# Will this change to a Trainium2 kernel pass its check?

The kernel runs 3 model parts in a row (eva02, sana, gemma270) on the 8 cores of one Trainium2 chip. It is written with Tile and Bass and kept as a source tree under src/, which a build step joins into one file. The check builds it, runs it in the instruction-level simulator with the race detector on, and compares the outputs with a reference. The source before the change passes.

## The change

~~~diff
--- a/src/common/stream.py
+++ b/src/common/stream.py
@@ -1,4 +1,5 @@
 from src.common.arena import BF16, SLOTS, SLOT
+DEPTH = 2
 class Load:
     def __init__(self, shape, parts):
         self.shape, self.parts = shape, parts
@@ -40,6 +41,8 @@
                 lane, count = self.credit[n - SLOTS]
                 if lane is not None:
                     self.nc.sync.wait_ge(lane.sem, count)
+            if n > DEPTH:
+                self.nc.sync.wait_ge(self.filled[(n - DEPTH) % SLOTS], self.target[n - DEPTH])
             view = self.view(n)
             for pick, src in self.loads[n].parts:
                 self.nc.sync.dma_start(out=pick(view), in_=src).then_inc(self.filled[n % SLOTS], 16)
~~~

## Review

The change adds to src/common/stream.py a wait on the sync queue for the filled semaphore of load n minus DEPTH before load n is started, for n above DEPTH. How are filled, target and credit set in this file, and which of its methods call the one that starts the loads?

~~~text
$ cat -n src/common/stream.py | sed -n '1,80p'
1	from src.common.arena import BF16, SLOTS, SLOT
2	class Load:
3	    def __init__(self, shape, parts):
4	        self.shape, self.parts = shape, parts
5	class Stream:
6	    def __init__(self, tc, arena):
7	        self.nc, self.arena = tc.nc, arena
8	        self.filled = [tc.alloc_semaphore(f"filled{i}") for i in range(SLOTS)]
9	        self.level = [0] * SLOTS
10	        self.slots = [arena.place(f"slot{i}", [128, SLOT // 2], BF16, "ring", i * SLOT) for i in range(SLOTS)]
11	        self.fences = {}
12	        self.loads, self.issued, self.taken, self.credit, self.target = [], 0, 0, {}, {}
13	    def add(self, loads):
14	        self.loads += loads
15	    def fence(self, name):
16	        self.fences[name] = len(self.loads)
17	    def lift(self, name, s, lane, count):
18	        del self.fences[name]
19	        self.pump(s, after=(lane, count))
20	    def slot(self, n):
21	        return self.slots[n % SLOTS]
22	    def view(self, n):
23	        shape = self.loads[n].shape
24	        size = 1
25	        for d in shape:
26	            size *= d
27	        flat = self.slot(n)[:, 0:size]
28	        if len(shape) == 1:
29	            return flat
30	        names = " ".join("abc"[:len(shape)])
31	        return flat.rearrange(f"p ({names}) -> p {names}", **dict(zip("abc", shape)))
32	    def pump(self, s, upto=None, after=None):
33	        if after:
34	            self.nc.sync.wait_ge(after[0].sem, after[1])
35	        while self.issued < min([upto or len(self.loads), len(self.loads), *self.fences.values()]):
36	            n = self.issued
37	            if n >= SLOTS:
38	                if n - SLOTS not in self.credit:
39	                    return
40	                lane, count = self.credit[n - SLOTS]
41	                if lane is not None:
42	                    self.nc.sync.wait_ge(lane.sem, count)
43	            view = self.view(n)
44	            for pick, src in self.loads[n].parts:
45	                self.nc.sync.dma_start(out=pick(view), in_=src).then_inc(self.filled[n % SLOTS], 16)
46	                self.level[n % SLOTS] += 16
47	            self.target[n] = self.level[n % SLOTS]
48	            s.hold(s.pe, max(s.pe.n, 1), self.slot(n))
49	            self.issued += 1
50	    def peek(self, n):
51	        return self.view(n)
52	    def landed(self, n):
53	        return self.filled[n % SLOTS], self.target[n]
54	    def take(self, s):
55	        n = self.taken
56	        self.taken += 1
57	        s.pe.wait_dma(self.filled[n % SLOTS], self.target[n])
58	        s.late.append((self.slot(n), lambda: n in self.credit))
59	        return n, self.view(n)
60	    def give(self, s, n, count):
61	        self.credit[n] = (s.pe, count)
62	        s.hold(s.pe, count, self.slot(n))
63	        self.pump(s)
64	    def settle(self):
65	        self.credit = {n: (None, 0) for n in self.credit}
66	def by_rows(src, k0, k1, pick=lambda v: v, cols=None, step=1):
67	    src = src[:, :] if cols is None else src[:, cols]
68	    out = []
69	    for k in range(k0, k1, step):
70	        n = min(step, k1 - k)
71	        part = src[k * 128:(k + n) * 128, :].rearrange("(k p) c -> p k c", k=n)
72	        out.append((lambda v, a=k - k0, b=k - k0 + n: pick(v)[:, a:b], part))
73	    return out
~~~

The read showed one semaphore per slot, target set to the level after the last part, and pump called from lift and give; SLOTS and outside callers were not shown. Candidate hazards: a filled semaphore reset or reused, a sync queue that now blocks, a scheduler reordering the wait. Where do SLOTS, filled, pump, lift, settle, landed and semaphore clears occur in src/?

~~~text
$ grep -rnE 'SLOTS|DEPTH|filled|pump\(|\.lift\(|settle|landed|clear|\.fence\(|sem_dec|reset|alloc_semaphore' src
src/sana/layer.py:11:    env.stream.lift("states", s, s.pe, s.pe.n)
src/sana/layer.py:29:    env.stream.settle()
src/sana/layer.py:34:    env.stream.settle()
src/sana/layer.py:53:    env.stream.settle()
src/sana/layer.py:69:    env.stream.settle()
src/schedule.py:20:    st.fence("stats")
src/schedule.py:26:    st.fence("states")
src/common/rowbias.py:6:        self.landed = tc.alloc_semaphore(name)
src/common/rowbias.py:11:            queue.dma_start(out=self.tile[p:p + 1, at:at + n], in_=vec[:].unsqueeze(0)).then_inc(self.landed, 16)
src/common/rowbias.py:13:        s.pe.wait_dma(self.landed, 16 * len(self.entries))
src/common/arena.py:3:SLOT, SLOTS = 7168, 14
src/common/arena.py:4:SIZES = {"consts": 6656, "rows": 5120, "cache": 34816, "land": 19520, "work": 46272, "ring": SLOTS * SLOT}
src/common/stream.py:1:from src.common.arena import BF16, SLOTS, SLOT
src/common/stream.py:8:        self.filled = [tc.alloc_semaphore(f"filled{i}") for i in range(SLOTS)]
src/common/stream.py:9:        self.level = [0] * SLOTS
src/common/stream.py:10:        self.slots = [arena.place(f"slot{i}", [128, SLOT // 2], BF16, "ring", i * SLOT) for i in range(SLOTS)]
src/common/stream.py:19:        self.pump(s, after=(lane, count))
src/common/stream.py:21:        return self.slots[n % SLOTS]
src/common/stream.py:32:    def pump(self, s, upto=None, after=None):
src/common/stream.py:37:            if n >= SLOTS:
src/common/stream.py:38:                if n - SLOTS not in self.credit:
src/common/stream.py:40:                lane, count = self.credit[n - SLOTS]
src/common/stream.py:45:                self.nc.sync.dma_start(out=pick(view), in_=src).then_inc(self.filled[n % SLOTS], 16)
src/common/stream.py:46:                self.level[n % SLOTS] += 16
src/common/stream.py:47:            self.target[n] = self.level[n % SLOTS]
src/common/stream.py:52:    def landed(self, n):
src/common/stream.py:53:        return self.filled[n % SLOTS], self.target[n]
src/common/stream.py:57:        s.pe.wait_dma(self.filled[n % SLOTS], self.target[n])
src/common/stream.py:63:        self.pump(s)
src/common/stream.py:64:    def settle(self):
src/common/lanes.py:39:        self.sets = [[tc.alloc_semaphore(f"{e}{i}") for e in ("pe", "act", "dve", "pool")] for i in range(2)]
src/common/consts.py:19:        self.landed = tc.alloc_semaphore("tables")
src/common/consts.py:21:        queue.dma_start(out=self.full[:], in_=self.nc.inline_tensor(tables(), name="tables")[:, :, :]).then_inc(self.landed, 16)
src/common/consts.py:34:        s.dve.wait_dma(self.landed, 16)
src/common/vectors.py:11:        self.landed, self.total = tc.alloc_semaphore(name), 0
src/common/vectors.py:12:    def load(self, s, queue, clear):
src/common/vectors.py:13:        if clear:
src/common/vectors.py:19:                queue.dma_start(out=self.rows[at:at + full, :], in_=vec[0:full * 128].rearrange("(k p) -> k p", p=128)).then_inc(self.landed, 16)
src/common/vectors.py:22:                queue.dma_start(out=self.rows[at + full:at + full + 1, 0:vec.shape[0] % 128], in_=vec[full * 128:].unsqueeze(0)).then_inc(self.landed, 16)
src/common/vectors.py:25:        s.pe.wait_dma(self.landed, self.total)
(51 lines in all)
~~~

The search showed SLOTS is 14, slots sit at distinct ring offsets, and settle and lift in src/sana/layer.py. The read of src/common/stream.py showed that the sync queue issues both the waits in pump and the transfers; what else runs on that queue was not shown. Which lines of src/ use nc.sync, and which other engines issue waits or transfers?

~~~text
$ grep -rnE 'sync\b|dma_start|wait_ge|wait_dma' src
src/common/rowbias.py:11:            queue.dma_start(out=self.tile[p:p + 1, at:at + n], in_=vec[:].unsqueeze(0)).then_inc(self.landed, 16)
src/common/rowbias.py:13:        s.pe.wait_dma(self.landed, 16 * len(self.entries))
src/common/outputs.py:12:            nc.gpsimd.dma_start(out=self.out[0:128, :], in_=self.tile[:, 0:self.width])
src/common/outputs.py:13:            nc.gpsimd.dma_start(out=self.out[128:1024, :], in_=self.rows[128:1024, :])
src/common/stream.py:34:            self.nc.sync.wait_ge(after[0].sem, after[1])
src/common/stream.py:42:                    self.nc.sync.wait_ge(lane.sem, count)
src/common/stream.py:45:                self.nc.sync.dma_start(out=pick(view), in_=src).then_inc(self.filled[n % SLOTS], 16)
src/common/stream.py:57:        s.pe.wait_dma(self.filled[n % SLOTS], self.target[n])
src/common/lanes.py:12:            self.eng.wait_ge(other.sem, n)
src/common/lanes.py:13:    def wait_dma(self, sem, n):
src/common/lanes.py:14:        self.eng.wait_ge(sem, n)
src/common/consts.py:21:        queue.dma_start(out=self.full[:], in_=self.nc.inline_tensor(tables(), name="tables")[:, :, :]).then_inc(self.landed, 16)
src/common/consts.py:34:        s.dve.wait_dma(self.landed, 16)
src/common/vectors.py:14:            queue.wait_ge(s.dve.sem, s.dve.sig(self.nc.vector.memset(self.rows[:], 0.0)))
src/common/vectors.py:19:                queue.dma_start(out=self.rows[at:at + full, :], in_=vec[0:full * 128].rearrange("(k p) -> k p", p=128)).then_inc(self.landed, 16)
src/common/vectors.py:22:                queue.dma_start(out=self.rows[at + full:at + full + 1, 0:vec.shape[0] % 128], in_=vec[full * 128:].unsqueeze(0)).then_inc(self.landed, 16)
src/common/vectors.py:25:        s.pe.wait_dma(self.landed, self.total)
src/gemma270/layer.py:28:    env.nc.sync.dma_start(out=out[:, :], in_=t["out_g"][0:16, :])
src/gemma270/cache.py:4:    nc.sync.wait_ge(lane.sem, n)
src/gemma270/cache.py:6:        nc.sync.dma_start(out=t["V"][:, b], in_=env.ins["gemma270_v_past"][b, 0].rearrange("(p t) e -> p t e", p=128)).then_inc(env.sem("values"), 16)
src/eva02/own_norm.py:7:    x = lambda q, i: q.dma_start(out=t["x4"][:, i], in_=g("x")[i * 128:i * 128 + 128, :]).then_inc(env.sem(f"x{i}"), 16)
src/eva02/own_norm.py:9:    x(nc.sync, 0)
src/eva02/own_norm.py:20:            nc.gpsimd.dma_start(out=t["angles"][:, i, half * 4:half * 4 + 4], in_=src).then_inc(env.sem("angles"), 16)
src/eva02/own_norm.py:21:    x(nc.sync, 3)
src/eva02/own_norm.py:22:    pid = nc.sync.partition_id()
src/eva02/own_norm.py:23:    nc.sync.dma_start(out=t["x_own"][:], in_=g("x")[bass.ds(pid // 2 * 128, 128), :]).then_inc(env.sem("x_own"), 16)
src/eva02/own_norm.py:24:    env.vec_a.load(s, nc.sync, True)
src/eva02/own_norm.py:25:    env.rows.load(nc.sync)
src/eva02/own_norm.py:26:    env.vec_b.load(s, nc.sync, True)
src/eva02/own_norm.py:34:        s.dve.wait_dma(env.sem(f"x{i}"), 16)
src/eva02/own_norm.py:74:    s.pe.wait_dma(*env.stream.landed(0))
src/eva02/own_norm.py:85:    s.dve.wait_dma(*env.stream.landed(0))
src/eva02/own_norm.py:91:    s.pool.wait_dma(env.sem("angles"), 64)
src/eva02/mlp_in.py:8:    s.pe.wait_dma(env.sem("x_own"), 16)
~~~

Sync also carries loads in src/eva02/own_norm.py and src/gemma270/cache.py. Which lines under src/eva02 open sections or call the stream, including where stats is lifted and the first pump stands?

~~~text
$ grep -rnE 'section|stream|pump|lift|settle|barrier|Switch|If\(' src/eva02
src/eva02/layer.py:4:    section, g = env.lanes.section, lambda n: env.ins["eva02_" + n]
src/eva02/layer.py:5:    with section("e_norm") as s:
src/eva02/layer.py:9:    with section("e_attention") as s:
src/eva02/layer.py:12:    env.stream.settle()
src/eva02/layer.py:13:    with section("e_out") as s:
src/eva02/layer.py:16:    env.stream.settle()
src/eva02/layer.py:17:    with section("e_gate") as s:
src/eva02/layer.py:20:    env.stream.settle()
src/eva02/layer.py:21:    with section("e_down") as s:
src/eva02/layer.py:25:    env.stream.settle()
src/eva02/project.py:10:        self.load, _ = env.stream.take(s)
src/eva02/gate.py:14:            loads[j] = [env.stream.take(s) for _ in range(2)]
src/eva02/gate.py:26:                env.stream.give(s, loads[j][i][0], done[i])
src/eva02/attention.py:14:    env.stream.pump(s, 14, after=(s.pe, pr.last))
src/eva02/attention.py:32:    env.stream.give(s, pr.load, pr.last)
src/eva02/loads.py:1:from src.common.stream import Load, by_rows
src/eva02/hidden.py:43:            loads.append(env.stream.take(s))
src/eva02/hidden.py:45:                env.stream.lift("stats", s, s.pe, s.pe.n)
src/eva02/hidden.py:75:        env.stream.give(s, n, last[1])
src/eva02/own_norm.py:13:    env.stream.pump(s, 1)
src/eva02/own_norm.py:71:    nc, ar, v, w = env.nc, env.arena, env.vec_n, env.stream.peek(0)
src/eva02/own_norm.py:74:    s.pe.wait_dma(*env.stream.landed(0))
src/eva02/own_norm.py:81:    s.uses(t["bias16"], env.stream.slot(0))
src/eva02/own_norm.py:84:    nc, v, w = env.nc, env.vec_n, env.stream.peek(0)
src/eva02/own_norm.py:85:    s.dve.wait_dma(*env.stream.landed(0))
src/eva02/mlp_in.py:19:    loads = [env.stream.take(s) for _ in range(3)]
src/eva02/mlp_in.py:27:        env.stream.give(s, n, p)
~~~

The search showed the first pump of one load in src/eva02/own_norm.py line 13; src/eva02/attention.py line 14 pumps with an upper bound of 14 after a PE count. Which loads are put on sync around it, now that each load from 3 waits for an earlier one?

~~~text
$ cat -n src/eva02/attention.py | sed -n '1,50p'
1	from src.common.warm import spin
2	from src.eva02.mixing import Mixing
3	from src.eva02.project import K, Q, V, Projections
4	from src.eva02.scores import Maxima
5	from src.gemma270 import cache
6	def run(env, s, t):
7	    pr, mx, mix = Projections(env, s, t), Maxima(env, s, t), Mixing(env, s, t)
8	    warm = lambda bank, n: spin(env.nc, s, env.arena, bank, env.consts.ident, t["raw"][:, K, 0:512], n, [])
9	    pr.finish((K, 0))
10	    pr.finish((Q, 0))
11	    pr.turn((K, 0))
12	    pr.finish((K, 1))
13	    pr.turn((Q, 0))
14	    env.stream.pump(s, 14, after=(s.pe, pr.last))
15	    pr.matmuls((V, 0), range(2))
16	    pr.turn((K, 1))
17	    pr.matmuls((V, 0), range(2, 5))
18	    for u in ((K, 0), (Q, 0)):
19	        s.pe.wait(*pr.turned[u])
20	    mx.unit(0, 0, 0, [pr.read[K, 1]])
21	    pr.finish((V, 0), range(5, 8))
22	    mx.unit(1, 0, 1, [pr.read[V, 0], pr.read[Q, 0]])
23	    pr.matmuls((Q, 1), range(4))
24	    mx.unit(2, 0, 0)
25	    pr.finish((Q, 1), range(4, 8))
26	    mx.unit(3, 0, 1)
27	    pr.matmuls((V, 1), range(3))
28	    pr.turn((Q, 1), on_pool=True)
29	    s.pe.wait(*pr.turned[K, 1])
30	    mx.unit(0, 1, 0)
31	    pr.finish((V, 1), range(3, 8))
32	    env.stream.give(s, pr.load, pr.last)
33	    cache.load_values(env, s, t, s.pe, pr.last)
34	    mx.unit(1, 1, 1)
35	    pr.values(0, 6, pr.free[6])
36	    mx.unit(2, 1, 0)
37	    pr.values(1, 4, [pr.read[V, 1], pr.read[Q, 1]])
38	    s.pe.wait(*pr.free[7][0])
39	    warm(7, 3)
40	    mx.unit(3, 1, 1)
41	    warm(7, 8)
42	    mx.read[3] = [pr.read["val", 0]]
43	    s.pe.wait(*pr.turned[Q, 1])
44	    mx.prepare(0)
45	    rows = mx.rows(0, 6)
46	    mix.open(0, mx.read[0] + mx.read[1])
47	    warm(7, 2)
48	    s.pe.wait(*pr.read["val", 1])
49	    def between(r):
50	        if r == 1:
~~~

src/eva02/attention.py gave projections through pr.load and a give at line 32, with the values load behind it on sync. src/gemma270/cache.py puts a lane wait and transfers on sync behind stream loads; on which lane and count does sync wait there?

~~~text
$ cat -n src/gemma270/cache.py | sed -n '1,50p'
1	from src.gemma270.loads import KEY_TILES
2	def load_values(env, s, t, lane, n):
3	    nc = env.nc
4	    nc.sync.wait_ge(lane.sem, n)
5	    for b in range(2):
6	        nc.sync.dma_start(out=t["V"][:, b], in_=env.ins["gemma270_v_past"][b, 0].rearrange("(p t) e -> p t e", p=128)).then_inc(env.sem("values"), 16)
7	    s.uses(t["V"])
8	def turn_keys(env, s, t, i, banks, free=(), lanes=None):
9	    nc, ar = env.nc, env.arena
10	    b, t0, t1 = KEY_TILES[i]
11	    load, w = env.stream.take(s)
12	    lanes, read, n = lanes or (s.act,), {}, 0
13	    for j in range(2):
14	        for a in range(t0, t1, 4):
15	            z, bank, lane = min(a + 4, t1), banks[n % len(banks)], lanes[n % len(lanes)]
16	            for x in read.get(bank, free):
17	                s.pe.wait(*x)
18	            for k in range(a, z):
19	                v = nc.tensor.transpose(ar.bank16(bank)[:, (k - a) * 128:(k - a) * 128 + 128], w[:, k - t0, j * 128:j * 128 + 128], env.consts.ident)
20	            p = s.pe.sig(v)
21	            lane.wait(s.pe, p)
22	            dst, src = t["KT"][:, b, j, a * 128:z * 128], ar.bank16(bank)[:, 0:(z - a) * 128]
23	            read[bank] = [(lane, lane.sig(nc.scalar.copy(dst, src) if lane is s.act else nc.vector.tensor_copy(dst, src)))]
24	            n += 1
25	    env.stream.give(s, load, p)
26	    s.uses(t["KT"])
27	    return [x for r in read.values() for x in r]
~~~

src/gemma270/cache.py showed sync waiting for a lane passed by src/eva02/attention.py as PE at pr.last. src/eva02/project.py takes the first load. What signal sets pr.last there?

~~~text
$ cat -n src/eva02/project.py | sed -n '1,50p'
1	from src.common.ops import ADD, FN, MULT
2	Q, K, V = 0, 1, 2
3	BANK = {(K, 0): 0, (K, 1): 1, (Q, 0): 2, (V, 0): 3, (Q, 1): 4, (V, 1): 5}
4	TURN = {(K, 0): 6, (K, 1): 7, (Q, 0): 6, (Q, 1): 7}
5	class Projections:
6	    def __init__(self, env, s, t):
7	        self.env, self.s, self.t = env, s, t
8	        self.nc, self.ar, self.c = env.nc, env.arena, env.consts
9	        self.raw, self.turned, self.free, self.read = {}, {}, {}, {}
10	        self.load, _ = env.stream.take(s)
11	        self.w = t["w_gain"]
12	    def matmuls(self, u, ks):
13	        i, ch = u
14	        for k in ks:
15	            for j in range(4):
16	                out = self.ar.bank(BANK[u])[:, j * 128:j * 128 + 128]
17	                v = self.nc.tensor.matmul(out, self.w[:, i, k, :], self.t[f"{'ab'[ch]}{j}"][:, k, :], start=k == 0 and j == 0, stop=k == 7 and j == 3)
18	        return v
19	    def finish(self, u, ks=range(8)):
20	        nc, s, (i, ch) = self.nc, self.s, u
21	        n = s.pe.sig(self.matmuls(u, ks))
22	        s.act.wait(s.pe, n)
23	        out = self.t["raw"][:, i, ch * 512:ch * 512 + 512]
24	        self.raw[u] = s.act.sig(nc.scalar.activation(out=out, in_=self.ar.bank(BANK[u]), func=FN.Identity, bias=self.t["bias"][:, i:i + 1], scale=1.0))
25	        self.read[u] = (s.act, self.raw[u])
26	        self.last = n
27	    def turn(self, u, on_pool=False):
28	        nc, s, t, (i, ch) = self.nc, self.s, self.t, u
29	        c5 = slice(ch * 512, ch * 512 + 512)
30	        bank, raw, b = self.ar.bank(TURN[u]), t["raw"][:, i, c5], len(self.turned) % 2
31	        s.pe.wait(s.act, self.raw[u])
32	        for w in self.free.get(TURN[u], []):
33	            s.pe.wait(*w)
34	        p = s.pe.sig(nc.tensor.matmul(bank, self.c.rot, raw, start=True, stop=True))
35	        s.pool.wait(s.act, self.raw[u])
36	        for w in self.free.get(("turn", b), []):
37	            s.pool.wait(*w)
38	            s.dve.wait(*w)
39	        a = s.pool.sig(nc.gpsimd.tensor_tensor(out=t["turn_a"][:, b], in0=raw, in1=t["trig"][:, 0, c5], op=MULT))
40	        s.dve.wait(s.pe, p)
41	        m = s.dve.sig(nc.vector.tensor_tensor(out=t["turn_b"][:, b], in0=bank, in1=t["trig"][:, 1, c5], op=MULT))
42	        self.free[TURN[u]] = [(s.dve, m)]
43	        lane, eng = (s.pool, nc.gpsimd) if on_pool else (s.dve, nc.vector)
44	        lane.wait(s.pool, a)
45	        lane.wait(s.dve, m)
46	        self.turned[u] = (lane, lane.sig(eng.tensor_tensor(out=t["qk"][:, i, c5], in0=t["turn_a"][:, b], in1=t["turn_b"][:, b], op=ADD)))
47	        self.free["turn", b] = [self.turned[u]]
48	    def values(self, ch, bank, free):
49	        nc, s, t = self.nc, self.s, self.t
50	        s.pe.wait(s.act, self.raw[V, ch])
~~~

pr.last is a PE signal after matmuls on w_gain. Loads with several parts put more than one transfer on a filled semaphore; which loads in src/ have how many parts, and does any take its source from another tile rather than an input?

~~~text
$ grep -rnE 'Load\(|by_rows\(' src
src/sana/loads.py:3:    return Load((3, 1152), by_rows(w, 3 * u, 3 * u + 3))
src/sana/loads.py:8:        out.append(Load((n, 1440), by_rows(g("w_mup"), k, k + n)))
src/sana/loads.py:11:    out.append(Load((3, 1152), by_rows(w, 9, 11) + [(lambda v: v[0:32, 2], w[1408:1440, :])]))
src/common/stream.py:66:def by_rows(src, k0, k1, pick=lambda v: v, cols=None, step=1):
src/gemma270/loads.py:5:    return [Load((t1 - t0, 256), [(lambda v: v, g("k_past")[b, 0].rearrange("(p t) e -> p t e", p=128)[:, t0:t1, :])])]
src/gemma270/loads.py:7:    out = [Load((n, 1024), by_rows(g("w_q"), k, k + n)) for k, n in ((0, 3), (3, 2))]
src/gemma270/loads.py:8:    out.append(Load((2, 5, 256), [x for i, n in enumerate(("w_k", "w_v")) for x in by_rows(g(n), 0, 5, lambda v, i=i: v[:, i], step=5)]))
src/gemma270/loads.py:9:    out += [Load((n, 640), by_rows(g("w_o"), k, k + n, step=2)) for k, n in ((0, 5), (5, 3))]
src/gemma270/loads.py:10:    out.append(Load((2, 5, 256), [x for i, n in enumerate(("w_gate", "w_up")) for x in by_rows(g(n), 0, 5, lambda v, i=i: v[:, i], step=5)]))
src/gemma270/loads.py:11:    out.append(Load((2, 640), by_rows(g("w_down"), 0, 2, step=2)))
src/eva02/loads.py:3:    qkv = [part for i, n in enumerate(("w_q", "w_k", "w_v")) for part in by_rows(g(n), 0, 8, lambda v, i=i: v[:, i], step=8)]
src/eva02/loads.py:4:    out = [Load((3, 8, 128), qkv)]
src/eva02/loads.py:6:        out.append(Load((b - a, 1024), by_rows(g("w_o"), a, b)))
src/eva02/loads.py:8:        out += [Load((8, 448), by_rows(g(n), 0, 8, cols=slice(j * 448, j * 448 + 448), step=2)) for n in ("w_gate", "w_up")]
src/eva02/loads.py:10:        out.append(Load((3, 1024), by_rows(g("w_down"), 3 * u, 3 * u + 3)))
src/eva02/loads.py:12:    out.append(Load((2, 1024), [(lambda v: v[:, 0], w[1152:1280, :]), (lambda v: v[0:64, 1], w[1280:1344, :])]))
~~~

Most loads have several parts; the key loads (src/gemma270/loads.py 5) have one, and the sources come from inputs by g. src/eva02/hidden.py line 45 lifts the stats fence with a wait of sync for PE; is that PE count signalled before PE needs a load that stands behind it on sync?

~~~text
$ cat -n src/eva02/hidden.py | sed -n '30,80p'
30	    return env.nc.tensor.matmul(env.arena.bank(bank), t["hidT"][0:p, tile, k, :], w[0:p, k % 3, ch * 512:ch * 512 + 512], start=first and k == 0, stop=k == 10)
31	def down_partner(env, s, t):
32	    nc, ar = env.nc, env.arena
33	    m, ready = scalars(env, s, t)
34	    spin(nc, s, ar, 6, env.consts.ident, t["h2T"][:].rearrange("p a b -> p (a b)")[:, 0:512], 7, [])
35	    par = turned(env, s, t, 1, m[1], ready[1], [4, 5], [], (s.act, s.dve))
36	    par.pair(0)
37	    par.pair(1)
38	    spin(nc, s, ar, 6, env.consts.ident, t["h2T"][:].rearrange("p a b -> p (a b)")[:, 0:512], 3, [])
39	    own = turned(env, s, t, 0, m[0], ready[0], [6, 7], [], (s.act, s.dve))
40	    loads, last = [], {}
41	    for k in range(11):
42	        if k % 3 == 0:
43	            loads.append(env.stream.take(s))
44	            if k == 0:
45	                env.stream.lift("stats", s, s.pe, s.pe.n)
46	        if k % 2 == 0 and k // 2 + 2 < 6:
47	            par.pair(k // 2 + 2)
48	        elif k % 2:
49	            own.pair(k // 2)
50	        s.pe.wait(*par.got[k])
51	        for ch in range(2):
52	            v = product(env, s, t, 1, k, ch, loads[-1][1], ch, True)
53	            if k == 10:
54	                last[ch] = s.pe.sig(v)
55	    own.pair(5)
56	    s.act.wait(s.pe, last[0])
57	    s.hold(s.act, s.act.sig(nc.scalar.copy(t["part_out"][:, 0:512], ar.bank(0))), t["part_out"], ar.pairs[0])
58	    s.dve.wait(s.pe, last[1])
59	    s.hold(s.dve, s.dve.sig(nc.vector.tensor_copy(t["part_out"][:, 512:1024], ar.bank(1))), t["part_out"], ar.pairs[0])
60	    s.hold_all(par.got[-3:], ar.pairs[2])
61	    s.hold_all(own.got[-3:], ar.pairs[3], t["hidT"])
62	    s.hold(s.pe, last[1], t["hid"], t["h2T"])
63	    s.uses(env.consts.half, env.vec_a.cols)
64	    return loads
65	def down_own(env, s, t, loads):
66	    last = {}
67	    for ch in range(2):
68	        env.rows.open(env.consts.ones, env.arena.bank(2 + ch), "e_b_down", slice(ch * 512, ch * 512 + 512))
69	    for k in range(11):
70	        for ch in range(2):
71	            v = product(env, s, t, 0, k, ch, loads[k // 3][1], 2 + ch, False)
72	            if k == 10:
73	                last[ch] = s.pe.sig(v)
74	    for n, _ in loads:
75	        env.stream.give(s, n, last[1])
76	    s.uses(t["hidT"], env.rows.tile)
77	    return last
78	def add_partner(env, s, t):
79	    return s.dve.sig(env.nc.vector.tensor_tensor(out=t["x2"][:], in0=t["x2"][:], in1=t["part_in"][:], op=ADD))
80	def residual(env, s, t, last, ch, ready):
~~~

src/eva02/hidden.py lifts stats at a PE count already signalled. src/sana/layer.py line 11 lifts states, with sync waiting for PE; is that PE count reached without a load standing behind it on sync?

~~~text
$ cat -n src/sana/layer.py | sed -n '1,70p'
1	from src.common.ops import ADD
2	from src.eva02 import hidden
3	from src.gemma270 import cache, hand
4	from src.common.warm import spin
5	from src.sana import attend, enter, mlp
6	def attention(env, s, t):
7	    q = attend.query(env, s, t)
8	    attend.open_residual(env, s, t)
9	    free = cache.turn_keys(env, s, t, 2, [3, 4], lanes=(s.act, s.dve))
10	    bd = attend.gather_states(env, s, t, free)
11	    env.stream.lift("states", s, s.pe, s.pe.n)
12	    mx = attend.mix(env, s, t, q, bd)
13	    norm = mlp.out_projection(env, s, t, mx)
14	    free = cache.turn_keys(env, s, t, 3, [0, 1, 2])
15	    h2 = mlp.second_norm(env, s, t, norm, free)
16	    mlp.keep_residual(env, s, t)
17	    env.nc.scalar.preload_act_table_set("gelu_apprx_tanh_and_others")
18	    up = []
19	    own = mlp.up(env, s, t, 0, t["h2T_s"], up, (0, 1, 2), free + [h2[5]], False, h2)
20	    s.hold(*own[7], env.arena.pairs[0])
21	    s.hold(*own[11], env.arena.pairs[1], t["hidT_s"])
22	    s.uses(*(t[n] for n in ("xh_s", "hT_s", "every", "qT", "bd", "mix_s", "mixT", "rden", "y")))
23	    s.uses(env.consts.half, env.vec_b.cols, env.rows.tile)
24	    return up
25	def enter_section(env, t, ex, loads):
26	    with env.lanes.section("s_enter") as s:
27	        enter.run(env, s, t, hidden.down_own(env, s, t, loads))
28	    ex.gather("states", t["every"][:], t["state"][:], block=True)
29	    env.stream.settle()
30	def attention_section(env, t, ex):
31	    with env.lanes.section("s_attention") as s:
32	        up = attention(env, s, t)
33	    ex.to_partner("h2_s", t["h2T_s_par"][:], t["h2T_s"][:])
34	    env.stream.settle()
35	    return up
36	def mlp_sections(env, t, ex, up):
37	    section, nc = env.lanes.section, env.nc
38	    with section("s_up") as s:
39	        down = []
40	        spin(nc, s, env.arena, 4, env.consts.ident, t["h2T_s"][:, 0:4, :].rearrange("p a b -> p (a b)"), 8, [])
41	        par = mlp.up(env, s, t, 1, t["h2T_s_par"], up, (4, 5, 6), [], True)
42	        done = mlp.down(env, s, t, 1, down, (7, 0, 1), par, False, [])
43	        for n in range(3):
44	            cols, lane = slice(n * 384, n * 384 + 384), (s.dve, s.act, s.dve)[n]
45	            lane.wait(s.pe, done[n])
46	            src = env.arena.bank((7, 0, 1)[n])[:, 0:384]
47	            v = lane.sig(nc.scalar.copy(t["part_s"][:, cols], src) if lane is s.act else nc.vector.tensor_copy(t["part_s"][:, cols], src))
48	            s.hold(lane, v, t["part_s"], env.arena.pairs[3], env.arena.pairs[0])
49	        nc.scalar.preload_act_table_set("abs_reciprocal_sqrt_and_small")
50	        s.hold(*par[11], env.arena.pairs[2], env.arena.pairs[3], t["hidT_s"])
51	        s.uses(t["h2T_s"], t["h2T_s_par"], env.vec_b.cols, env.consts.half)
52	    ex.to_partner("part_s", t["part_s_in"][:], t["part_s"][:])
53	    env.stream.settle()
54	    with section("s_down") as s:
55	        done = mlp.down(env, s, t, 0, down, (2, 3, 4), None, True, [])
56	        for n, _ in down:
57	            env.stream.give(s, n, done[2])
58	        x = s.dve.sig(nc.vector.tensor_tensor(out=t["x3"][:], in0=t["x3"][:], in1=t["part_s_in"][:], op=ADD))
59	        y = []
60	        s.dve.wait(s.dve, x)
61	        for n in range(3):
62	            cols = slice(n * 384, n * 384 + 384)
63	            s.dve.wait(s.pe, done[n])
64	            y.append((s.dve, s.dve.sig(nc.vector.tensor_tensor(out=t["y1"][:, cols], in0=t["x3"][:, cols], in1=env.arena.bank(2 + n)[:, 0:384], op=ADD))))
65	        s.hold(*y[2], t["y1"])
66	        hand.turn_last_rows(env, s, t, y[0:2], 6, [])
67	        s.uses(t["x3"], t["part_s_in"], t["hidT_s"], env.rows.tile, env.consts.half, *env.arena.pairs[1:4])
68	    ex.swap("tokens", t["x_in"][:], t["hand"][:].rearrange("p s k b -> p s (k b)"), block=True)
69	    env.stream.settle()
~~~

The states lift in src/sana/layer.py line 11 uses a PE count already signalled. Which docs lines speak of DMAs that share one semaphore and of a wait for their sum?

~~~text
$ grep -rnE '(same|one|shared?) semaphore|partial(ly)? .*semaphore|intermediate (value|count)' docs/trainium-docs
(library or docs, not printed)
~~~

The docs at 05-dma-engines.md 152 say that, with two DMAs in flight on one semaphore, a wait for 16·(k+1) may be met before all of DMA k is in, since increments of DMA k+1 count too. Cross-section order on sync was not fully shown. Does the changed kernel pass?

## Verdict

1. The change makes sync wait, before load n above 2, until load n-2 has landed. It removes no wait and moves no memory; slots stay at i*7168 in ring (arena.py 3, stream.py 10).
2. Slot reuse: before and after, stream.py 37-42 waits for the credit of load n-14; after settle the entries stay, with lane None and count 0, so line 41 skips that wait. The change removes no wait here. Slot reuse is closed.
3. Count: target is the level after the last part (stream.py 44-47), so it is the sum of all increments issued on that semaphore. Load n-2 uses slot (n-2)%14; the next load there is n+12, which is issued later on the same queue. No partial sum is awaited. Closed by these lines; the detector's own rule was not printed.
4. Deadlock: load n-2 was issued earlier on sync than the wait for it. The lifts (hidden.py 45, layer.py 11 of sana) wait for PE counts already signalled, and cache.py 4 waits for PE at pr.last. The new wait adds no edge to PE.
5. Section order: a wait in a later section needs the earlier section first on sync. PE relies on the like at stream.py 57. Weighed as partly open and likely harmless.
6. The result is likely slower loads and a correct run.

Forecast: passes.

## The check

~~~text
tile_stack_eva02_sana_gemma270.py: 42 modules, 1767 lines
Relative error of output 0 in the simulator: 4.780e-03
Relative error of output 1 in the simulator: 4.270e-03
Relative error of output 2 in the simulator: 5.753e-03
1 passed
~~~

## What the pass rests on

The check printed that the changed kernel passes, so the verdict stands, though a pass does not show why. The point chosen is the count in src/common/stream.py: each wait asks for a value that loads already issued on sync reach. What does the check print when the value needs one more transfer on that semaphore?

The value target[n - DEPTH] equals the sum of the increments that sync has already issued on that filled semaphore, so the new wait ends by itself. With 16 more, the wait before load 3 needs an increment on filled1 beyond those of load 1. The next load on filled1 is load 15, which stands behind this wait on sync. Sync should block there, PE should then lack the loads that it takes, and the run should end as a deadlock.

~~~diff
--- a/src/common/stream.py
+++ b/src/common/stream.py
@@ -42,7 +42,7 @@
                 if lane is not None:
                     self.nc.sync.wait_ge(lane.sem, count)
             if n > DEPTH:
-                self.nc.sync.wait_ge(self.filled[(n - DEPTH) % SLOTS], self.target[n - DEPTH])
+                self.nc.sync.wait_ge(self.filled[(n - DEPTH) % SLOTS], self.target[n - DEPTH] + 16)
             view = self.view(n)
             for pick, src in self.loads[n].parts:
                 self.nc.sync.dma_start(out=pick(view), in_=src).then_inc(self.filled[n % SLOTS], 16)
~~~

The build likely succeeds and the run likely ends as a deadlock in which sync waits for the semaphore filled1, since its next increment belongs to load 15 behind that wait.

~~~text
tile_stack_eva02_sana_gemma270.py: 42 modules, 1767 lines
E   concourse.bass_interp.DeadlockException: Deadlock detected!
Core 1 deadlocked waiting for Sem110 (filled1), sem=48 is_ge 64 in I-2673
Core 1 deadlocked waiting for Sem103 (dve0), sem=37 is_ge 40 in I-3278
Core 1 deadlocked waiting for Sem101 (pe0), sem=13 is_ge 14 in I-3250
Core 1 deadlocked waiting for Sem112 (filled3), sem=0 is_ge 32 in I-24116
Core 1 deadlocked waiting for Sem102 (act0), sem=8 is_ge 16 in I-24151:  PL EventSemaphore wait:S[act0]>=16 wait:S[dve0]>=48  layer=timed_kernel
(cores stuck: [0, 1, 2, 3, 4, 5, 6, 7]; every core's waits and its program are in check.log)
1 failed
~~~

## Why

In src/common/stream.py the added wait on sync, ahead of each load n above DEPTH, asks filled[(n - DEPTH) % SLOTS] for target[n - DEPTH], the level recorded after the last part of a load issued earlier on sync. It therefore needs no transfer from behind itself, and the changed kernel passed. With 16 added to that value the run deadlocked: on core 1 filled1 stood at 48 against 64, and filled3 at 0 against 32, in line with load 3 standing behind the blocked wait. The runs do not isolate slot reuse or the order of sync between sections. To carry away: in the versions that passed, the waits on filled semaphores asked for levels recorded from loads already issued, and the run hung when the added sync wait asked for 16 more.

Read before the verdict: src/common/stream.py:1-80, src/eva02/attention.py:1-50, src/gemma270/cache.py:1-50, src/eva02/project.py:1-50, src/eva02/hidden.py:30-80, src/sana/layer.py:1-70.
